# Will this change to a Trainium2 kernel pass its check?

The kernel runs 3 model parts in a row (gemma, jetmoe, whisper) on the 8 cores of one Trainium2 chip. It is written with Tile and Bass and kept as a source tree under src/, which a build step joins into one file. The check builds it, runs it in the instruction-level simulator with the race detector on, and compares the outputs with a reference. The source before the change passes.

## The change

~~~diff
--- a/src/common/plan.py
+++ b/src/common/plan.py
@@ -67,8 +67,8 @@
     "temp": _on("temp", 0, 3584),
     "w_mid": _on("slot5", 0, 18432),
     "w_up": _on("slot7", 0, 18432),
-    "w_down": _on("slot3", 0, 18432),
-    "memT": _on("slot9", 0, 16384),
+    "w_down": _on("slot9", 0, 16384),
+    "memT": _on("slot3", 0, 18432),
     "kv": _on("routed", 0, 16384),
     "land": _on("slot0", 0, 16384),
     "small": _on("slot2", 0, 8192),
@@ -132,6 +132,7 @@
         "self_pT": 6,
         "self_mix": 5,
         "memT": (0, 1),
+        "kv_beside_sums": (4, 1),
         "kv": (2, 3, 4),
         "kv_last": (6, 7),
         "columns": (5, 6),
--- a/src/jetmoe/config.py
+++ b/src/jetmoe/config.py
@@ -43,7 +43,9 @@
     + [(r, 4, 10, 6) for r in range(10, 22, 4)]
 )
 COMPLETE = (7, 9, 12, 12)
-SEND_BEHIND = 2 * N_PIECES + COMPLETE[1]
+FIRST = COMPLETE[1] + 1
+URGENT = 2 * N_PIECES + FIRST
+SEND_BEHIND = URGENT - 1
 def input_shard_spec():
     return {
         "w_gate": (EIGHT, None, None),
--- a/src/jetmoe/down.py
+++ b/src/jetmoe/down.py
@@ -3,7 +3,7 @@
 from src.common.steps import critical, step
 from src.common.types import ACT, BF16, DVE, N_CORES, P, ts
 from src.jetmoe.config import (
-    COMPLETE, CUT_BANKS, DOWN, DOWN_BANKS, GROUPS, LAST, NF, N_BANKS, N_GROUPS, N_PIECES, PER_BANK, SEND_BEHIND, SUMS, TB,
+    COMPLETE, CUT_BANKS, DOWN, DOWN_BANKS, FIRST, GROUPS, LAST, NF, N_BANKS, N_GROUPS, N_PIECES, PER_BANK, SEND_BEHIND, SUMS, TB,
     TURN_BANKS, WIN, in_batch,
 )
 from src.jetmoe.routed import slots_matmul
@@ -68,7 +68,6 @@
     i, at = in_batch(g)
     src, dst = k.bank[TURN_BANKS[g][u]][:].bitcast(BF16)[:, 0:width], k.y_send[i][:, u, at : at + width]
     step(getattr(k.nc, name), [(p.turned[g], u + 1)], lambda: copy(k.nc, (DVE, ACT)[u], dst, src), p.rows[g])
-FIRST = COMPLETE[1] + 1
 SHARED_BEHIND = {n: n - 1 for n in range(1, TB + 1)}
 TURN_BEHIND = COMPLETE[0] + 2
 def piece_slots(k, first, end):
@@ -76,10 +75,11 @@
 def down_section(k, p):
     b = k.bank
     done = {
+        (p.summed, 1): piece_slots(k, 0, 2),
         (p.sent, TB): [k.s_send, k.hs_all, k.wsd],
         (p.rows[0], 2): [k.y_send[0], b[0], b[1]],
         (p.rows[1], 2): [k.y_send[1], b[2], b[3], b[6], b[7], k.yw, k.const.ident],
-        (p.full[1], 1): [b[4], b[5], k.hid, *piece_slots(k, 0, FIRST)],
+        (p.full[1], 1): [b[4], b[5], k.hid, *piece_slots(k, 2, FIRST)],
     }
     with critical(k, "down", done):
         for n in range(FIRST):
--- a/src/jetmoe/order.py
+++ b/src/jetmoe/order.py
@@ -94,12 +94,12 @@
     place_send(k)
 def rows(k):
     down_section(k, k.p)
-    k.map.free("sg", "hs_all")
+    k.map.free("sg", "hs_all", "slot3", "slot4")
     shared_rows_exchange(k)
     k.arrivals = [send_rows(k, i) for i in range(LAST)]
 def last_rows(k):
     last_rows_section(k, k.p)
-    k.map.free(*(f"slot{i}" for i in range(RING)), "routed")
+    k.map.free(*(f"slot{i}" for i in range(RING) if i not in (3, 4)), "routed")
     k.arrivals.append(send_rows(k, LAST))
 def collect_first(k):
     for i in range(LAST):
--- a/src/schedule.py
+++ b/src/schedule.py
@@ -6,7 +6,7 @@
 from src.gemma.plan import place_output
 from src.gemma.order_mlp import down_tile, end as end_gemma, first_units, last_share, other_units
 from src.jetmoe.combine import store, sum_batch
-from src.jetmoe.config import D as D_JETMOE, EARLY, LAST, OWN, RING, TB, batch_columns
+from src.jetmoe.config import D as D_JETMOE, EARLY, LAST, OWN, RING, TB, URGENT, batch_columns
 from src.jetmoe.loads import load_gates, load_ring, weight_pieces
 from src.jetmoe.order import (
     begin_start, collect_first, end, fall_back, first_part, fourth_part, gate_projection, gather, last_rows, last_sums,
@@ -16,12 +16,12 @@
 from src.jetmoe.plan import add_slots, place_gates, place_last_bank, place_ring
 from src.jetmoe.route import load_slots_in_use
 from src.whisper.config import D as D_WHISPER
-from src.whisper.loads import load_first, load_second
+from src.whisper.loads import load_first, load_keys, load_second
 from src.whisper.order import (
-    background, before_x, first_norm, first_residual, mix, mlp_half as whisper_mlp, queries, scores, second_residual,
+    before_x, first_keys, first_norm, first_residual, mix, mlp_half as whisper_mlp, queries, scores, second_residual,
     self_attention, spread_vectors,
 )
-from src.whisper.plan import open_exchange, place_first, place_late, place_middle, place_small, place_x
+from src.whisper.plan import open_exchange, place_first, place_keys, place_late, place_middle, place_small, place_x
 def early_pieces(j, end, after=None):
     first = len(j.ring.slots)
     add_slots(j, end)
@@ -79,7 +79,7 @@
     j.map.free("keep", "temp")
     place_x(w)
     gate_projection(j, w.x_landing)
-    load_ring(j, RING, None)
+    load_ring(j, RING, URGENT)
     up_projection(j)
 def jetmoe_to_whisper(j, w):
     def hand_on(k, i):
@@ -89,9 +89,13 @@
             to_everyone(k.ex, w.x_landing, slice(cols.start, cols.start + n), k.near[i][0:OWN:TB, 0, 0:n])
     rows(j)
     place_first(w)
+    place_keys(w)
+    load_keys(w)
+    load_ring(j, URGENT, None)
     load_first(w)
     w.warm = Warm(w, j.warm.zeros)
     before_x(w)
+    first_keys(w, [j.bank[b] for b in j.map.banks("turned")[0]])
     for i in range(LAST):
         sum_batch(j, i)
         hand_on(j, i)
@@ -102,7 +106,6 @@
     load_second(w, handed_on)
     open_exchange(w)
     collect_first(j)
-    background(w)
 def whisper(j, w):
     place_small(w)
     first_norm(w, lambda: last_sums(j))
--- a/src/whisper/cross_kv.py
+++ b/src/whisper/cross_kv.py
@@ -1,11 +1,19 @@
 from itertools import count
 from src.common.matmul import accumulate, affine, copy, turn
-from src.common.types import ACT, ALU, BF16, DVE, P, ts
+from src.common.types import ACT, ALU, BF16, DVE, F32, P, ts
 from src.whisper.config import HF, NF, NK
 from src.whisper.prologue import vector_units
+def borrowed(tiles):
+    def place(what, shape, dtype, turn):
+        bank, (p, *dims) = tiles[turn % len(tiles)][:], shape
+        bank = bank if dtype == F32 else bank.bitcast(dtype)
+        if len(dims) == 1:
+            return bank[0:p, 0 : dims[0]]
+        return bank[0:p, 0 : dims[0] * dims[1]].rearrange("p (a c) -> p a c", a=dims[0])
+    return place
 def transpose(k, f, half):
     def unit():
-        pt = k.map.bank("memT", [P, 5, P], BF16, turn=half)
+        pt = k.psum("memT", [P, 5, P], BF16, half)
         k.last = turn(k.nc, k.const.ident, [(pt[:, a, :], k.mem[f][:, 5 * half + a :: NK]) for a in range(5)])
         dst = k.memT[:, 5 * half : 5 * half + 5, ts(f, P)]
         return lambda: copy(k.nc, (DVE, ACT)[half], dst, pt[:])
@@ -60,9 +68,9 @@
 def reads(name, pending):
     return pending[0] == "T" and name[0] != "T" and pending[1] == name[1]
 def kv_units(k):
-    k.kv_banks, turns = "kv", count()
+    turns = count()
     def bank(shape):
-        return k.map.bank(k.kv_banks, shape, turn=next(turns))
+        return k.psum(k.kv_banks, shape, F32, next(turns))
     units = vector_units(k, bank)
     for f in range(NF):
         v = v_frames(k, f, bank)
--- a/src/whisper/loads.py
+++ b/src/whisper/loads.py
@@ -2,16 +2,19 @@
 from src.whisper.config import NK, NM
 def vectors(k):
     first = [(k.rowsA[n : n + 1], s) for n, s in enumerate(("g_a", "b_a"))]
-    first += [(k.b_qkv[:, n], "b_" + s) for n, s in enumerate("qkv")] + [(k.b_ck[:], "b_ck")]
+    first += [(k.b_qkv[:, n], "b_" + s) for n, s in enumerate("qkv")]
     norms = [(k.rowsB[n : n + 1], s) for n, s in enumerate(("g_c", "b_c", "g_m", "b_m"))]
     rest = [(k.rowsO[n : n + 1], s) for n, s in enumerate(("b_o", "b_co", "b_down"))]
     rest += [(k.b_cv[:], "b_cv"), (k.b_cq[:], "b_cq")]
-    groups = (([k.rowsA, k.b_qkv, k.b_ck], first), ([k.rowsB], norms), ([k.rowsO, k.b_cv, k.b_cq], rest))
+    groups = (([k.rowsA, k.b_qkv], first), ([k.rowsB], norms), ([k.rowsO, k.b_cv, k.b_cq], rest))
     return [Load(tiles, [(dst, as_row(k.ins[s])) for dst, s in rows]) for tiles, rows in groups]
 def halves(tiles, src):
     return [whole(tile, src[:, 5 * n : 5 * n + 5]) for n, tile in enumerate(tiles)]
 def mem(k, f):
     return whole(k.mem[f], by_tile(k.ins["mem"])[:, f])
+def load_keys(k):
+    keys = [mem(k, 0), *halves(k.w_ck, by_partition(k.ins["w_ck"])), *(mem(k, f) for f in (1, 2, 3))]
+    k.stream.section("whisper_keys", [whole(k.b_ck, as_row(k.ins["b_ck"])), *keys])
 def load_first(k):
     w_qkv = [whole(w, by_partition(k.ins["w_" + s])) for w, s in zip(k.w_qkv, "qkv")]
     k.stream.section("whisper_first", [*vectors(k), *w_qkv])
@@ -21,12 +24,9 @@
     full = Load([k.w_oO], [(k.w_oO[:, 0::2], wo[0:128]), (k.w_oO[:, 1::2], wo[192:320])])
     middle = Load([k.w_oC], [(k.w_oC[:].rearrange("p q c -> p (q c)"), mid)])
     up_bias = Load([k.b_up], [(k.b_up[:], as_row(k.ins["b_up"]))])
-    keys = [mem(k, 0), *halves(k.w_ck, by_partition(k.ins["w_ck"])), mem(k, 1), mem(k, 2)]
-    k.stream.section("whisper_second", [*keys, full, middle, mem(k, 3), up_bias], after=after, window=[(3, 3)])
-def middle_loads(k):
-    w_cq = whole(k.w_cq, by_partition(k.ins["w_cq"]))
-    groups = [mem(k, 4), w_cq, mem(k, 5)], halves(k.w_cv, by_partition(k.ins["w_cv"]))
-    return [[piece for load in group for piece in load.pieces] for group in groups]
+    loads = [mem(k, 4), full, middle, mem(k, 5), whole(k.w_cq, by_partition(k.ins["w_cq"]))]
+    values = halves(k.w_cv, by_partition(k.ins["w_cv"]))
+    k.stream.section("whisper_second", [*loads, *values, up_bias], after=after, window=[(3, 3)])
 def late_loads(k):
     ins = k.ins
     wco = ins["w_co"][:, :].rearrange("(i r) c -> r i c", r=320)
--- a/src/whisper/order.py
+++ b/src/whisper/order.py
@@ -7,9 +7,9 @@
     cross_mix, cross_norm, cross_out, cross_q, cross_q_tiles, cross_qc_tile, cross_scores, cross_softmax,
     cross_spread, cross_transpose, fold_cq, spread_cq, swap_cq,
 )
-from src.whisper.cross_kv import kv_units, reads, swap_k, swap_v
+from src.whisper.cross_kv import borrowed, kv_units, reads, swap_k, swap_v
 from src.whisper.layer_norm import ln1_normalize, ln1_transpose
-from src.whisper.loads import late_loads, middle_loads
+from src.whisper.loads import late_loads
 from src.whisper.mlp import (
     down, exchange_partials, final_residual, fold_up, gather_output, mlp, reduce_columns, store,
 )
@@ -25,16 +25,19 @@
 def spread_vectors(k):
     feature_columns(k, k.rowsA, k.lnA, k.map.bank("ln_rows", [P, NK, 2]))()
     qkv_bias(k)
-def background(k):
+def first_keys(k, banks):
+    k.kv_banks, k.psum = "kv_beside_sums", borrowed(banks)
     k.bg = Background(k, kv_units(k), reads)
-    k.late = late_loads(k)
-    k.middle = middle_loads(k)
+    k.bg.run("T00 T01 k_bias K00 T10 T11 K01 K10 K11")
+    k.bg.settle()
+    k.psum = k.map.bank
 def first_norm(k, meanwhile):
     ln1_normalize(k)
-    k.bg.run("T00 T01")
-    k.warm(3, 4)
+    k.bg.run("T20 T21")
+    k.bg.settle()
+    k.warm(2, 4)
     ln1_transpose(k)
-    meanwhile()
+    k.bg.run("K20 K21")
     out = residual_columns(k)
     project_qkv(k, 0)
     project_qkv(k, 1)
@@ -42,58 +45,58 @@
     evacuate_qk(k)
     swap_c(k)
     project_qkv(k, 2)
+    meanwhile()
+    k.kv_banks = "kv"
 def self_attention(k):
-    run = k.bg.run
+    run, k.bg.loads = k.bg.run, late_loads(k)
     self_transposes(k)
     self_scores(k, 0)
     self_scores(k, 1)
     evacuate_v(k)
-    run("k_bias K00a K01a")
-    k.warm(2, 0)
+    run("T30 T31 M0")
+    k.warm(1, 0)
     self_softmax(k, 0)
     self_softmax(k, 1)
     self_mix_transpose(k, (0, 1))
     k.warm(1, 0)
     self_mix_o(k)
     gather_mix_o(k)
-    run("K00b")
+    run("K30")
     self_transposes_c(k)
-    run("T10")
+    run("T40")
     self_scores(k, 2)
-    run("T11")
+    run("T41")
     self_softmax(k, 2)
-    run("K01b T20")
+    run("K31 T50")
     self_mix_transpose(k, (2,))
     k.warm(1, 4)
     self_mix_c(k)
     gather_mix_c(k)
     row_tables(k)
     clear_middle_head(k)
-    run("K10 K11 T21")
-    k.stream.behind(k.middle[0], k.last)
+    run("T51 M2 K40")
+    k.bg.settle()
+    swap_k(k, 0, 4)
 def first_residual(k):
     run = k.bg.run
-    run("M0 own K20")
+    run("own K41")
     k.res1 = residual(k, "residual", k.xb, 4, 0, "res1")
-    o_projection(k, lambda: run("K21 T30"), lambda: run("T31"))
-    k.stream.behind(k.middle[1], k.sums_sent)
+    o_projection(k, lambda: run("K50"), lambda: run("K51"))
 def queries(k):
     bg = k.bg
-    bg.run("norms K30")
-    bg.run("T40 K31")
+    bg.run("norms M4 v_bias")
+    bg.settle()
+    swap_k(k, 4, 6)
     fold_cq(k)
-    bg.loads += k.late
-    bg.run("T41 M2")
+    bg.run("V00 V01")
     spread_cq(k)
-    bg.run("K40")
-    swap_k(k, 0, 4)
-    bg.run("T50 T51 K41")
+    bg.run("V10")
     cross_q(k)
-    bg.run("K50 K51 M4 v_bias", load=False)
+    bg.run("V11", load=False)
     swap_cq(k)
     cross_q_tiles(k)
     bg.settle()
-    swap_k(k, 4, 6)
+    swap_v(k, 0, 2)
     k.kv_banks = "kv_last"
     k.res2 = residual(k, "residual2", k.x1f, 5, 2, "res2", more=6)
 def value(k, f, load=True):
@@ -101,9 +104,6 @@
     k.bg.settle()
     swap_v(k, f, f + 1)
 def scores(k):
-    k.bg.run("V00 V01 V10 V11")
-    k.bg.settle()
-    swap_v(k, 0, 2)
     cross_scores(k, 0)
     cross_qc_tile(k)
     cross_softmax(k, 0)
--- a/src/whisper/plan.py
+++ b/src/whisper/plan.py
@@ -34,6 +34,9 @@
     k.xn = m.tile("temp", "xn", [T, D])
     k.qk = m.tile("temp", "qk", [T, 2, CW])
     k.v = m.tile("temp", "v", [T, CW])
+def place_keys(k):
+    k.memT = k.map.tile("memT", "memT", [P, NK, HF])
+    k.kn = k.map.tile("memT", "kn", [P, 2 * HF])
 def place_middle(k):
     m = k.map
     k.mem += [m.tile("w_mid", f"mem{f}", [P, D]) for f in (4, 5)]
@@ -45,8 +48,6 @@
     k.b_up = m.tile("w_up", "b_up", [1, UP])
     k.w_down = m.tile("w_down", "w_down", [P, NM, D])
     k.P = [m.tile(region, f"P{j}", [120, 2 * HF]) for j, region in enumerate(("w_up", "w_down"))]
-    k.memT = m.tile("memT", "memT", [P, NK, HF])
-    k.kn = m.tile("kv", "kn", [P, 2 * HF])
     k.vn = m.tile("kv", "vn", [P, NF, 320])
     k.kco = m.tile("kv", "kco", [P, HF])
 def place_small(k):
~~~

## Review

The diff swaps the regions of w_down and memT and adds the bank group kv_beside_sums in src/common/plan.py, so the placement table decides which bytes and PSUM banks two live tiles could share. Which regions and offsets does src/common/plan.py set around the first of these hunks, and who else lies in slot3 and slot9?

~~~text
$ cat -n src/common/plan.py | sed -n '40,119p'
40	    "early": (_GEMMA["work"][0] + 16896, 5504),
41	    "gates": _GEMMA["gates"],
42	    "route": (_GEMMA["h2"][0], 4512),
43	    "hidden": (_GEMMA["h2"][0], 3200),
44	    "zeros": (_GEMMA["wr"][0] + 8192, 1024),
45	    "hs_all": (_GEMMA["hid3"][0] + 16384, 11264),
46	    "arrive": (_GEMMA["h2"][0], 8192),
47	    "near": (_GEMMA["h2"][0] + 8192, 10240),
48	    "xT": (_GEMMA["w0"][0], 16384),
49	    "routed": (_GEMMA["w0"][0], 16384),
50	    "rows": (_GEMMA["w0"][0] + 16384, 16256),
51	    "sg": (_GEMMA["rows"][0], 14784),
52	    "temp": (_GEMMA["mine"][0], 3584),
53	    "keep": _GEMMA["keep"],
54	    "send": (_GEMMA["work"][0], 8192),
55	    "dense_a": (_GEMMA["hid3"][0] + 16384, 11264),
56	    "dense_b": (_GEMMA["rows"][0], 11264),
57	    "dense_w": (_GEMMA["h2"][0], 18432),
58	}
59	def _on(name, offset, size):
60	    return (_JETMOE[name][0] + offset, size)
61	_WHISPER = {
62	    "x": (_end(_JETMOE, "temp"), 2560),
63	    "load1": _on("sg", 0, 18432),
64	    "load2": _on("hs_all", 0, 11264),
65	    "load3": _on("shared", 8192, 8704),
66	    "keep": _on("keep", 0, 4288),
67	    "temp": _on("temp", 0, 3584),
68	    "w_mid": _on("slot5", 0, 18432),
69	    "w_up": _on("slot7", 0, 18432),
70	    "w_down": _on("slot3", 0, 18432),
71	    "memT": _on("slot9", 0, 16384),
72	    "kv": _on("routed", 0, 16384),
73	    "land": _on("slot0", 0, 16384),
74	    "small": _on("slot2", 0, 8192),
75	    "residual": _on("early", 0, 5504),
76	    "late1": _on("rows", 0, 12288),
77	    "residual2": _on("rows", 12288, 3968),
78	    "late2": _on("arrive", 0, 8192),
79	}
80	PLAN = {"all": _ALL, "gemma": _GEMMA, "jetmoe": _JETMOE, "whisper": _WHISPER}
81	BANKS = {
82	    "gemma": {
83	        "xT": (0, 1, 6),
84	        "k": 2,
85	        "v": 3,
86	        "q": (4, 5),
87	        "rot": 7,
88	        "scores": 6,
89	        "pT": 1,
90	        "mix": 7,
91	        "g_a2": 0,
92	        "g_m2": 2,
93	        "y": (2, 3),
94	        "row_y": 1,
95	        "row_x": 7,
96	        "row_z": 0,
97	        "sum_y": 0,
98	        "sum_x": 6,
99	        "sum_z": 0,
100	        "x1T": 0,
101	        "r2": 6,
102	        "w_gate": (4, 2),
103	        "w_up": (5, 3),
104	        "w_gate_section": (0, 2, 4),
105	        "w_up_section": (1, 3, 5),
106	        "y2": (6, 7),
107	    },
108	    "jetmoe": {
109	        "route": 5,
110	        "weigh": 4,
111	        "all": tuple(range(N_BANKS)),
112	        "x_turned": (6, 0),
113	        "shared": (0, 0, 6, 0),
114	        "shared_turned": (6, 7),
115	        "shared_rows": (6, 7),
116	        "gathered": (1, 2, 3, 4, 5, 7),
117	        "dense": (1, 2, 3, 6),
118	        "cut": ({"vector": 0, "scalar": 1}, {"vector": 2, "scalar": 3}, {"vector": 4}, {"scalar": 5}),
119	        "turned": ((6, 7), (6, 7), (6, 7), (6, 7)),
~~~

Lines 70 and 71 show w_down on slot3 with 18432 bytes and memT on slot9 with 16384, and the diff swaps the two places; the banks of memT and kv lie below line 119, and the turned entry there names banks 6 and 7 for each group. Which whisper users does the table give banks 0, 1, 4, 6 and 7, which the diff now takes earlier for memT, kv_beside_sums and the borrowed tiles?

~~~text
$ cat -n src/common/plan.py | sed -n '119,180p'
119	        "turned": ((6, 7), (6, 7), (6, 7), (6, 7)),
120	        "sums": ({"vector": 0, "scalar": 1}, {"vector": 2, "scalar": 3}, {"vector": 2}, {"scalar": 3}),
121	    },
122	    "whisper": {
123	        "ln_rows": 5,
124	        "b_qkv": 4,
125	        "hT": (7, 5),
126	        "x_own": 4,
127	        "qk": 6,
128	        "v": 7,
129	        "qkT": 5,
130	        "qkcT": 7,
131	        "self_scores": (6, 5, 7),
132	        "self_pT": 6,
133	        "self_mix": 5,
134	        "memT": (0, 1),
135	        "kv": (2, 3, 4),
136	        "kv_last": (6, 7),
137	        "columns": (5, 6),
138	        "gram": 7,
139	        "cq_rows": 0,
140	        "cq_gb": 5,
141	        "cq": 7,
142	        "cqT": 7,
143	        "cqcT": 5,
144	        "cross_scores": (0, 3),
145	        "cross_pT": (0, 1, 3, 4),
146	        "norm": 0,
147	        "cross_mix": (2, 5),
148	        "upgb": 4,
149	        "x2T": 7,
150	        "up": (0, 1, 2, 3, 4),
151	        "spread3": 6,
152	        "down": (7, 5, 0),
153	        "reduce": 4,
154	    },
155	}
~~~

The diff removes background from src/whisper/order.py and adds first_keys, which runs T00 to K11 through borrowed banks 6 and 7 before the sums of the first batches. In which order do first_norm and self_attention run those units beside their own steps?

~~~text
$ cat -n src/whisper/order.py | sed -n '1,75p'
1	from src.common.order import Background, look_back
2	from src.common.spread import feature_columns
3	from src.common.types import P
4	from src.whisper.columns import co_projection, o_projection, residual
5	from src.whisper.config import NK
6	from src.whisper.cross_attn import (
7	    cross_mix, cross_norm, cross_out, cross_q, cross_q_tiles, cross_qc_tile, cross_scores, cross_softmax,
8	    cross_spread, cross_transpose, fold_cq, spread_cq, swap_cq,
9	)
10	from src.whisper.cross_kv import kv_units, reads, swap_k, swap_v
11	from src.whisper.layer_norm import ln1_normalize, ln1_transpose
12	from src.whisper.loads import late_loads, middle_loads
13	from src.whisper.mlp import (
14	    down, exchange_partials, final_residual, fold_up, gather_output, mlp, reduce_columns, store,
15	)
16	from src.whisper.prologue import clear_middle_head, constants, core_registers, qkv_bias, residual_columns, row_tables
17	from src.whisper.self_attn import (
18	    evacuate_qk, evacuate_v, gather_mix_c, gather_mix_o, project_qkv, self_mix_c, self_mix_o, self_mix_transpose,
19	    self_scores, self_softmax, self_transposes, self_transposes_c, swap_c,
20	)
21	def before_x(k):
22	    k.nc.scalar.preload_act_table_set("natural_log_exp_and_others")
23	    constants(k)
24	    core_registers(k)
25	def spread_vectors(k):
26	    feature_columns(k, k.rowsA, k.lnA, k.map.bank("ln_rows", [P, NK, 2]))()
27	    qkv_bias(k)
28	def background(k):
29	    k.bg = Background(k, kv_units(k), reads)
30	    k.late = late_loads(k)
31	    k.middle = middle_loads(k)
32	def first_norm(k, meanwhile):
33	    ln1_normalize(k)
34	    k.bg.run("T00 T01")
35	    k.warm(3, 4)
36	    ln1_transpose(k)
37	    meanwhile()
38	    out = residual_columns(k)
39	    project_qkv(k, 0)
40	    project_qkv(k, 1)
41	    out()
42	    evacuate_qk(k)
43	    swap_c(k)
44	    project_qkv(k, 2)
45	def self_attention(k):
46	    run = k.bg.run
47	    self_transposes(k)
48	    self_scores(k, 0)
49	    self_scores(k, 1)
50	    evacuate_v(k)
51	    run("k_bias K00a K01a")
52	    k.warm(2, 0)
53	    self_softmax(k, 0)
54	    self_softmax(k, 1)
55	    self_mix_transpose(k, (0, 1))
56	    k.warm(1, 0)
57	    self_mix_o(k)
58	    gather_mix_o(k)
59	    run("K00b")
60	    self_transposes_c(k)
61	    run("T10")
62	    self_scores(k, 2)
63	    run("T11")
64	    self_softmax(k, 2)
65	    run("K01b T20")
66	    self_mix_transpose(k, (2,))
67	    k.warm(1, 4)
68	    self_mix_c(k)
69	    gather_mix_c(k)
70	    row_tables(k)
71	    clear_middle_head(k)
72	    run("K10 K11 T21")
73	    k.stream.behind(k.middle[0], k.last)
74	def first_residual(k):
75	    run = k.bg.run
~~~

Line 28 of src/whisper/order.py and lines 134 and 135 of plan.py show the old background and banks: 0 and 1 for memT, 2 to 4 for kv, while line 120 of plan.py gives sums banks 0 to 3. The diff frees slot3 and slot4 early. What sizes and addresses do the slots have, and which other regions cover them?

~~~text
$ cat -n src/common/plan.py | sed -n '1,40p'
1	SBUF_BYTES = 212_832
2	BANK_BYTES = 2048
3	N_BANKS = 8
4	def _stack(base, sizes):
5	    spans = {}
6	    for name, size in sizes.items():
7	        spans[name] = (base, size)
8	        base += size
9	    return spans
10	def _end(spans, name):
11	    return sum(spans[name])
12	_GEMMA = _stack(
13	    0,
14	    {
15	        "hid0": 18432,
16	        "hid1": 18432,
17	        "hid2": 18432,
18	        "hid3": 18432,
19	        "wo": 9216,
20	        "h2": 18432,
21	        "wr": 9216,
22	        "w0": 24576,
23	        "w1": 24576,
24	        "w2": 24576,
25	        "work": 22400,
26	        "keep": 4288,
27	        "gates": 256,
28	    },
29	)
30	_ALL = {"const": (_end(_GEMMA, "gates"), 1568)}
31	_GEMMA["w1_down"] = (_GEMMA["w1"][0], 8064)
32	_GEMMA["rows"] = (_GEMMA["w2"][0], 18432)
33	_GEMMA["mine"] = (_end(_GEMMA, "rows"), 4736)
34	def _slots(*places):
35	    spans = [(_GEMMA[name][0] + offset + 8192 * i, 8192) for name, offset, count in places for i in range(count)]
36	    return {f"slot{i}": span for i, span in enumerate(spans)}
37	_JETMOE = {
38	    **_slots(("w1", 8064, 2), ("wr", 0, 1), ("hid0", 0, 2), ("hid1", 0, 2), ("hid2", 0, 2), ("hid3", 0, 2)),
39	    "shared": (_GEMMA["work"][0], 16896),
40	    "early": (_GEMMA["work"][0] + 16896, 5504),
~~~

Lines 34 to 38 of plan.py put slot3 and slot4 at bytes 0 to 16384 of hid0 and slot9 with slot10 at bytes 0 to 16384 of hid3, so memT on slot3 fills the 18432 bytes of hid0 (line 15). The diff makes URGENT from N_PIECES and FIRST. What are RING, N_PIECES and COMPLETE, so which ring pieces likely lie in slots 3 and 4?

~~~text
$ cat -n src/jetmoe/config.py | sed -n '1,50p'
1	from src.common.matmul import Accumulators
2	from src.common.plan import BANKS
3	from src.common.types import EIGHT, N_CORES, P
4	T = 512
5	TB = T // P
6	D = 2048
7	ND = D // P
8	E = 8
9	F = 2816
10	NF = F // P
11	FS = 1408
12	FSL = FS // N_CORES
13	FSA, FSB = P, FSL - P
14	FSJ = FSL // 16
15	DSL = D // N_CORES
16	OWN = T // N_CORES
17	QOWN = OWN // TB
18	EPS = 1e-5
19	CAP = 168
20	WIN = 32
21	STRIDE = 170
22	PER_BANK = 3
23	SUMS = Accumulators(PER_BANK, CAP, STRIDE)
24	N_BANKS = 8
25	UNIT = 2048
26	PIECE = 2 * UNIT
27	N_PIECES = ND * F // PIECE
28	BLOCKS_PER_PIECE = PIECE // P
29	RING = 11
30	EARLY = 5
31	BLOCKS_BEFORE = 11
32	GROUPS = ((0, 6), (6, 4), (10, 3), (13, 3))
33	N_GROUPS = len(GROUPS)
34	DOWN_BANKS = ((0, 3), (3, 3), (6, 2), (8, 2), (10, 3), (13, 3))
35	CUT_BANKS, TURN_BANKS, SUM_BANKS = (BANKS["jetmoe"][name] for name in ("cut", "turned", "sums"))
36	BATCHES = ((0,), (1,), (2, 3))
37	LAST = 2
38	IN_SBUF = (2, 4, 8)
39	DOWN = (
40	    [(r, 2, 0, 16) for r in range(0, 10, 2)]
41	    + [(r, 4, 0, 6) for r in range(10, 22, 4)]
42	    + [(r, 6, 6, 4) for r in range(10, 22, 6)]
43	    + [(r, 4, 10, 6) for r in range(10, 22, 4)]
44	)
45	COMPLETE = (7, 9, 12, 12)
46	SEND_BEHIND = 2 * N_PIECES + COMPLETE[1]
47	def input_shard_spec():
48	    return {
49	        "w_gate": (EIGHT, None, None),
50	        "w_up": (EIGHT, None, None),
~~~

RING is 11, N_PIECES is 16 times 2816 over 4096, thus 11, and FIRST is 10, so URGENT is 32: by ring order down pieces 3 and 4 likely sit in slots 3 and 4, and pieces 11 and 12 in slots 0 and 1. After which matmuls does p.full count in src/jetmoe/down.py, and do later groups read pieces 0 to 4 again?

~~~text
$ cat -n src/jetmoe/down.py | sed -n '14,93p'
14	    b, slot = down_place(blk)
15	    return slots_matmul(
16	        k, SUMS.one(k.bank[b:], slot), w, k.hid[:, fb, :],
17	        first=fb == 0, start=fb == 0 and slot == 0, stop=fb == NF - 1,
18	    )
19	def down_order(n):
20	    _, rows, col, cols = DOWN[n]
21	    groups = [GROUPS[g] for g in range(N_GROUPS) if COMPLETE[g] == n]
22	    spans = [range(first - col, first - col + count) for first, count in groups] or [range(cols)]
23	    return [(a, c) for span in spans for a in range(rows) for c in span]
24	def see_hidden(k, p, banks):
25	    if banks > p.seen:
26	        k.nc.tensor.wait_ge(p.upped, banks)
27	        p.seen = banks
28	def down_pieces(k, p, pieces):
29	    for n in pieces:
30	        row, _, col, cols = DOWN[n]
31	        piece = k.ring.take(k.nc.tensor, 2 * N_PIECES + n)
32	        order = down_order(n)
33	        ends = {sum(GROUPS[g]) - 1: p.full[g] for g in range(N_GROUPS) if COMPLETE[g] == n}
34	        for a, c in order:
35	            fb, blk = row + a, col + c
36	            need = max(down_place(blk)[0], fb // PER_BANK) + 1
37	            see_hidden(k, p, need)
38	            mm = down_matmul(k, piece[:, ts(a * cols + c, P)], fb, blk)
39	            sems = [ends[blk]] if fb == NF - 1 and blk in ends else []
40	            p.signal(mm, *(sems + [p.freed] * ((a, c) == order[-1])))
41	def cut_windows(k, p, g, name):
42	    if name not in CUT_BANKS[g]:
43	        return
44	    nc, b = k.nc, CUT_BANKS[g][name]
45	    at, n = DOWN_BANKS[b]
46	    getattr(nc, name).wait_ge(p.full[g], 1)
47	    sums = SUMS.of_bank(k.bank[b], n)
48	    for c in range(N_CORES):
49	        src = sums[:, :, bass.ds(k.start_of[c], WIN)].rearrange("p a (u r) -> p a u r", u=2)
50	        dst = k.yw[:, at : at + n, :, c, :]
51	        last = nc.vector.tensor_copy(dst, src) if name == "vector" else nc.scalar.copy(dst, src)
52	    last.then_inc(p.cut[g], 1)
53	def turn_windows(k, p, g):
54	    nc, ident = k.nc, k.const.ident
55	    first, n = GROUPS[g]
56	    nc.tensor.wait_ge(p.cut[g], len(CUT_BANKS[g]))
57	    if g == 0:
58	        nc.tensor.wait_ge(p.sent, TB)
59	    elif TURN_BANKS[g] == TURN_BANKS[g - 1]:
60	        nc.tensor.wait_ge(p.rows[g - 1], 2)
61	    for u, b in enumerate(TURN_BANKS[g]):
62	        tb = k.bank[b][:].bitcast(BF16)
63	        for a in range(n):
64	            mm = nc.tensor.transpose(tb[:, ts(a, P)], k.yw[:, first + a, u].rearrange("p s r -> p (s r)"), ident[:])
65	            p.signal(mm, *[p.turned[g]] * (a == n - 1))
66	def copy_rows(k, p, g, name):
67	    u, width = ("vector", "scalar").index(name), GROUPS[g][1] * P
68	    i, at = in_batch(g)
69	    src, dst = k.bank[TURN_BANKS[g][u]][:].bitcast(BF16)[:, 0:width], k.y_send[i][:, u, at : at + width]
70	    step(getattr(k.nc, name), [(p.turned[g], u + 1)], lambda: copy(k.nc, (DVE, ACT)[u], dst, src), p.rows[g])
71	FIRST = COMPLETE[1] + 1
72	SHARED_BEHIND = {n: n - 1 for n in range(1, TB + 1)}
73	TURN_BEHIND = COMPLETE[0] + 2
74	def piece_slots(k, first, end):
75	    return k.ring.holding(2 * N_PIECES + first, 2 * N_PIECES + end)
76	def down_section(k, p):
77	    b = k.bank
78	    done = {
79	        (p.sent, TB): [k.s_send, k.hs_all, k.wsd],
80	        (p.rows[0], 2): [k.y_send[0], b[0], b[1]],
81	        (p.rows[1], 2): [k.y_send[1], b[2], b[3], b[6], b[7], k.yw, k.const.ident],
82	        (p.full[1], 1): [b[4], b[5], k.hid, *piece_slots(k, 0, FIRST)],
83	    }
84	    with critical(k, "down", done):
85	        for n in range(FIRST):
86	            down_pieces(k, p, [n])
87	            if n in SHARED_BEHIND:
88	                see_hidden(k, p, N_BANKS)
89	                shared_down_products(k, p, SHARED_BEHIND[n])
90	            if n == TURN_BEHIND:
91	                turn_windows(k, p, 0)
92	        turn_windows(k, p, 1)
93	        take_shared_rows(k, p)
~~~

Lines 82, 85 to 93 show down_section taking pieces 0 to 9 once each on nc.tensor before p.full[1] frees slots 3 and 4; the diff's early wait on p.summed is not decided there. first_keys runs kv_units through borrowed banks 6 and 7. Which tiles, engines and order do transpose, the K units and v_frames use in src/whisper/cross_kv.py?

~~~text
$ cat -n src/whisper/cross_kv.py | sed -n '1,80p'
1	from itertools import count
2	from src.common.matmul import accumulate, affine, copy, turn
3	from src.common.types import ACT, ALU, BF16, DVE, P, ts
4	from src.whisper.config import HF, NF, NK
5	from src.whisper.prologue import vector_units
6	def transpose(k, f, half):
7	    def unit():
8	        pt = k.map.bank("memT", [P, 5, P], BF16, turn=half)
9	        k.last = turn(k.nc, k.const.ident, [(pt[:, a, :], k.mem[f][:, 5 * half + a :: NK]) for a in range(5)])
10	        dst = k.memT[:, 5 * half : 5 * half + 5, ts(f, P)]
11	        return lambda: copy(k.nc, (DVE, ACT)[half], dst, pt[:])
12	    return unit
13	def k_heads(k, f, n, bank):
14	    cell = {}
15	    dst, bias = k.kn[:, HF * n + 128 * f : HF * n + 128 * f + 128], k.b_ckf[:, n : n + 1]
16	    cols = slice(192 * n, 192 * n + 128)
17	    def multiply(half):
18	        pairs = [(k.w_ck[half][:, a, cols], k.memT[:, 5 * half + a, ts(f, P)]) for a in range(5)]
19	        k.last = accumulate(k.nc, cell["ps"][:], pairs, first=half == 0, last=half == 1)
20	    def first():
21	        cell["ps"] = bank([P, P])
22	        multiply(0)
23	    def second():
24	        multiply(1)
25	        ps = cell["ps"]
26	        if n == 0:
27	            return lambda: k.nc.vector.tensor_scalar(out=dst, in0=ps[:], scalar1=bias, scalar2=None, op0=ALU.add)
28	        return lambda: affine(k.nc, ACT, dst, ps[:], 1.0, bias)
29	    def whole():
30	        first()
31	        return second()
32	    return first, second, whole
33	def k_middle(k, f, bank):
34	    def unit():
35	        ps = bank([P, P])
36	        for a in range(NK):
37	            for b in range(2):
38	                k.nc.tensor.matmul(
39	                    ps[64 * b : 64 * b + 64, :], lhsT=k.w_ck[a // 5][:, a % 5, 128:192],
40	                    rhs=k.memT[:, a, ts(f + b, P)], start=a == 0, stop=a == NK - 1,
41	                )
42	        def out():
43	            for b in range(2):
44	                half = slice(64 * b, 64 * b + 64)
45	                affine(k.nc, ACT, k.kco[0:64, ts(f + b, P)], ps[half, :], 1.0, k.b_ckf[half, 2:3])
46	        return out
47	    return unit
48	def v_frames(k, f, bank):
49	    cell = {}
50	    def pairs(half):
51	        return [(k.memT[:, 5 * half + a, ts(f, P)], k.w_cv[half][:, a, :]) for a in range(5)]
52	    def first():
53	        cell["ps"] = bank([P, 320])
54	        k.last = accumulate(k.nc, cell["ps"][:], pairs(0), last=False)
55	    def second():
56	        ps = cell["ps"]
57	        k.last = accumulate(k.nc, ps[:], pairs(1), first=False)
58	        return lambda: k.nc.vector.tensor_tensor(out=k.vn[:, f, :], in0=ps[:], in1=k.b_cvb[:], op=ALU.add)
59	    return first, second
60	def reads(name, pending):
61	    return pending[0] == "T" and name[0] != "T" and pending[1] == name[1]
62	def kv_units(k):
63	    k.kv_banks, turns = "kv", count()
64	    def bank(shape):
65	        return k.map.bank(k.kv_banks, shape, turn=next(turns))
66	    units = vector_units(k, bank)
67	    for f in range(NF):
68	        v = v_frames(k, f, bank)
69	        for n in range(2):
70	            units[f"T{f}{n}"] = transpose(k, f, n)
71	            for part, unit in zip(("a", "b", ""), k_heads(k, f, n, bank)):
72	                units[f"K{f}{n}{part}"] = unit
73	            units[f"V{f}{n}"] = v[n]
74	        if f % 2 == 0:
75	            units[f"M{f}"] = k_middle(k, f, bank)
76	    return units
77	def swap_k(k, lo, hi):
78	    at = slice(128 * lo, 128 * hi)
79	    def moves(par):
80	        other = (1 - par) * HF
~~~

Lines 13 to 32 of cross_kv.py show K units with a slice of k.b_ckf taken when the unit is made and copies, which read that bias, handed back for later; with two borrowed tiles, a copy emitted after the next writer of its own bank would lose values. Where in src does Background define the delay, and where are b_ckf and p.summed placed and counted?

~~~text
$ grep -rnE 'look_back|self\.pending|b_ckf|\.summed|"hs_all"|def settle|def run\(|reads\(|"shared"|k\.mem =|w_ck =|\.behind\(|last_sums|class Background' src
src/jetmoe/shared.py:6:    return k.bank[k.map.banks("shared")[b]]
src/jetmoe/shared.py:54:        p.signal(mm, *[p.summed] * (j == FSJ - 1))
src/jetmoe/shared.py:58:        step(k.nc.scalar, [(p.summed, b + 1)], lambda: k.nc.scalar.copy(rows, place), p.sent)
src/jetmoe/order.py:97:    k.map.free("sg", "hs_all")
src/jetmoe/order.py:107:def last_sums(k):
src/jetmoe/order.py:112:def settle(k):
src/jetmoe/plan.py:12:    k.ws = m.tile("shared", "ws", [P, 2, ND, FSL])
src/jetmoe/plan.py:13:    k.wsd = m.tile("shared", "wsd", [P, FSJ, DSL])
src/jetmoe/plan.py:51:    k.hs_all = m.tile("hs_all", "hs_all", [P, FSJ, T])
src/jetmoe/plan.py:64:    k.map.free("shared")
src/jetmoe/routed.py:29:    def run(self, order, before=()):
src/whisper/cross_kv.py:15:    dst, bias = k.kn[:, HF * n + 128 * f : HF * n + 128 * f + 128], k.b_ckf[:, n : n + 1]
src/whisper/cross_kv.py:45:                affine(k.nc, ACT, k.kco[0:64, ts(f + b, P)], ps[half, :], 1.0, k.b_ckf[half, 2:3])
src/whisper/cross_kv.py:60:def reads(name, pending):
src/whisper/prologue.py:60:        return lambda: copy(nc, DVE, k.b_ckf[:], ps[:])
src/whisper/order.py:1:from src.common.order import Background, look_back
src/whisper/order.py:73:    k.stream.behind(k.middle[0], k.last)
src/whisper/order.py:79:    k.stream.behind(k.middle[1], k.sums_sent)
src/whisper/order.py:133:    k.stream.behind(k.bg.loads, k.sums_sent)
src/whisper/order.py:144:    look_back(k.nc, [k.x_landing, *k.w_qkv, *k.w_ck, *k.mem[:4], k.w_oO, k.w_oC, k.rowsB, k.rowsO, k.b_up])
src/whisper/order.py:145:    look_back(k.nc, [*k.landing, k.hid, k.y3])
src/whisper/plan.py:10:    k.w_ck = [m.tile("load1", f"w_ck{n}", [P, 5, 320]) for n in range(2)]
src/whisper/plan.py:15:    k.mem = [m.tile("load2", f"mem{f}", [P, D]) for f in range(4)]
src/whisper/plan.py:29:    k.b_ckf = m.tile("keep", "b_ckf", [P, 3], F32)
src/schedule.py:2:from src.common.order import Warm, look_back
src/schedule.py:12:    begin_start, collect_first, end, fall_back, first_part, fourth_part, gate_projection, gather, last_rows, last_sums,
src/schedule.py:71:    look_back(g.nc, [g.out_all[NT - 1]])
src/schedule.py:108:    first_norm(w, lambda: last_sums(j))
src/common/order.py:3:def run(steps, count=None):
src/common/order.py:17:def look_back(nc, tiles):
src/common/order.py:32:class Background:
src/common/order.py:35:        self.evacuate, self.pending = None, ""
src/common/order.py:37:    def run(self, names, load=True):
src/common/order.py:39:            assert not self.pending or not self.needs(name, self.pending), (name, self.pending)
src/common/order.py:42:            self.evacuate, self.pending = after, name
src/common/order.py:44:                self.k.stream.behind([self.loads.pop(0)], self.k.last)
src/common/order.py:45:    def settle(self):
src/common/order.py:48:        self.evacuate, self.pending = None, ""
src/common/plan.py:39:    "shared": (_GEMMA["work"][0], 16896),
src/common/plan.py:45:    "hs_all": (_GEMMA["hid3"][0] + 16384, 11264),
(45 lines in all)
~~~

The delay is in Background, src/common/order.py lines 32 to 48; b_ckf sits in region keep and its copy is prologue.py line 60. kv_beside_sums names bank 4, which plan.py line 126 gives to x_own, and the diff settles nothing between K20 K21 and residual_columns. When does Background emit a held copy, so which of K20 and K21 is still unread when x_own takes bank 4?

~~~text
$ cat -n src/common/order.py | sed -n '1,72p'
1	from concourse import mybir
2	from src.common.types import P
3	def run(steps, count=None):
4	    while count is None or count > 0:
5	        try:
6	            next(steps)
7	        except StopIteration:
8	            return
9	        if count is not None:
10	            count -= 1
11	def start_after(tc, what, earlier, reason="keep bulk loads out of the exchange's way"):
12	    data = mybir.DependencyInfo(mybir.DependencyClass.Sync, mybir.DependencyReason.DATA)
13	    tc.add_manual_dep(what, earlier.ins.name, data, reason=reason)
14	def ignore(tc, later, earlier, reason):
15	    for one in earlier:
16	        tc.declare_no_dep(later.ins, one.ins, reason=reason)
17	def look_back(nc, tiles):
18	    nc.sync.keepalive_nop([nc.sync.lower_ap(tile[:]) for tile in tiles])
19	WIDTH = 512
20	def make_zeros(k, region):
21	    zeros = k.map.tile(region, "zeros", [P, WIDTH])
22	    k.nc.vector.memset(zeros[:], 0.0)
23	    return zeros
24	class Warm:
25	    def __init__(self, k, zeros, place=None):
26	        self.k, self.zeros = k, zeros
27	        self.place = place or (lambda bank: k.map.bank(bank, [P, WIDTH]))
28	    def __call__(self, count, bank):
29	        out, zeros = self.place(bank), self.zeros
30	        for _ in range(count):
31	            self.k.nc.tensor.matmul(out[:], zeros[:, 0:P], zeros[:], start=True, stop=True)
32	class Background:
33	    def __init__(self, k, units, needs):
34	        self.k, self.units, self.needs = k, units, needs
35	        self.evacuate, self.pending = None, ""
36	        self.loads = []
37	    def run(self, names, load=True):
38	        for name in names.split():
39	            assert not self.pending or not self.needs(name, self.pending), (name, self.pending)
40	            after = self.units.pop(name)()
41	            self.settle()
42	            self.evacuate, self.pending = after, name
43	            if self.loads and load:
44	                self.k.stream.behind([self.loads.pop(0)], self.k.last)
45	    def settle(self):
46	        if self.evacuate:
47	            self.evacuate()
48	        self.evacuate, self.pending = None, ""
~~~

Lines 40 to 42 of src/common/order.py emit a unit before the copy of the unit ahead of it, so K21's copy is still held back while residual_columns runs. The turn counter of cross_kv.py line 63 decides its bank, and K00, K01, K10 and K11 each take one turn. How many turns does k_bias take in src/whisper/prologue.py, and when is the x_own bank taken?

~~~text
$ cat -n src/whisper/prologue.py | sed -n '14,93p'
14	        setattr(k, name, value)
15	def constants(k):
16	    nc = k.nc
17	    nc.gpsimd.memset(k.mask[:], 0.0)
18	    select(nc, k.mask[:], ALU.is_ge, MASKED, 0, 1, -1)
19	    nc.vector.memset(k.second[:, 0:1], 0.0)
20	    nc.vector.memset(k.second[:, 1:2], 1.0)
21	    nc.vector.memset(k.eps[:], EPS)
22	    for t in (k.QA, k.QB, k.QC):
23	        nc.vector.memset(t[:], 0.0)
24	    with nc.allow_low_precision("sums of one 1 and zeros"):
25	        by_row = k.const.ident[:].rearrange("p (r s) -> p s r", s=16)
26	        nc.vector.tensor_reduce(out=k.every16[:], in_=by_row, axis=AX, op=ALU.add)
27	def clear_middle_head(k):
28	    for t in (k.kco, k.kcr):
29	        k.nc.gpsimd.memset(t[64:128, :], 0.0)
30	def row_tables(k):
31	    nc = k.nc
32	    nc.gpsimd.memset(k.sel[:], 1.0)
33	    nc.gpsimd.memset(k.tok[:], 0.0)
34	    nc.gpsimd.memset(k.tokC[:], 0.0)
35	    for j, n in enumerate((NA, NB)):
36	        select(nc, k.sel[:, j, 0:64], ALU.is_ge, 0.0, n - 1, -1, 0)
37	        select(nc, k.sel[:, j, 64:128], ALU.is_ge, 0.0, -n, 1, 0)
38	        cols = k.tok[:, j, 0:NA] if j == 0 else k.tok[:, j, NA:T]
39	        select(nc, cols, ALU.not_equal, 1.0, 0, 1, -1)
40	        select(nc, cols, ALU.not_equal, 1.0, -n, 1, -1)
41	    select(nc, k.tokC[:], ALU.not_equal, 1.0, -2 * NB, 1, -1)
42	def qkv_bias(k):
43	    ps = k.map.bank("b_qkv", [T, 3, CW])
44	    spread_row(k, ps[:], k.b_qkv[:])
45	    copy(k.nc, ACT, k.b_qkvb[:], ps[:])
46	def own_columns(k, m):
47	    return bass.ds(k.col0 + m, CW // 2, 2)
48	def residual_columns(k):
49	    pt = k.map.bank("x_own", [80, 2, T], BF16)
50	    turn(k.nc, k.const.ident, [(pt[:, m, :], k.x[:, own_columns(k, m)]) for m in range(2)])
51	    return lambda: copy(k.nc, DVE, k.xb[:], pt[:])
52	def vector_units(k, bank):
53	    nc = k.nc
54	    def k_bias():
55	        ps = bank([P, 3])
56	        for n in range(2):
57	            gather_columns(k, ps[:, n : n + 1], k.b_ck[:, 192 * n : 192 * n + 128])
58	        for lo in (0, 64):
59	            gather_columns(k, ps[lo : lo + 64, 2:3], k.b_ck[:, 128:192])
60	        return lambda: copy(nc, DVE, k.b_ckf[:], ps[:])
61	    def norms():
62	        return feature_columns(k, k.rowsB, k.lnB, bank([P, NK, 4]))
63	    def own():
64	        ps = bank([80, 2, 7])
65	        for m in range(2):
66	            product(nc, ps[:, m, 0:4], k.rowsB[:, own_columns(k, m)], k.const.ident[:4, :4])
67	            gather_columns(k, ps[:, m, 4:7], k.rowsO[:, m::2])
68	        return lambda: copy(nc, DVE, k.own[:], ps[:])
69	    def v_bias():
70	        ps = bank([P, 320])
71	        spread_row(k, ps[:], k.b_cv[:])
72	        return lambda: copy(nc, ACT, k.b_cvb[:], ps[:])
73	    return dict(k_bias=k_bias, norms=norms, own=own, v_bias=v_bias)
~~~

k_bias takes one turn (line 55), so K20 is turn 5 and K21 turn 6; of the pair (4, 1) an even turn would be bank 4, the bank that residual_columns takes at line 49 while K21's copy is still pending. Does map.bank choose by turn modulo the tuple, and what does it do to the bank's older tile; which lines in src/common define that?

~~~text
$ grep -rnE 'def (bank|banks|tile|free|_free|release|place|take|_take|open|close)\b|turn[ ,)%=]|\.release|\.free\(|free_tile|tile_pool|self\.(live|held|psum|bank|tiles|open|owner|spans|owners)|class Map|class .*Map' src/common
src/common/handover.py:4:    return [tile[:].rearrange("p r c -> p (r c)")[:, 0:width] for tile in tiles]
src/common/registers.py:6:    return values
src/common/registers.py:9:        self.nc, self.held = nc, {}
src/common/registers.py:11:        if queue not in self.held:
src/common/registers.py:12:            self.held[queue] = queue.partition_id()
src/common/registers.py:13:        return self.held[queue]
src/common/registers.py:21:    return {
src/common/arena.py:9:    return -(-size // _ALIGN) * _ALIGN
src/common/arena.py:12:        self.sbuf, self.psum = sbuf, psum
src/common/arena.py:15:        self.bank_tiles = 0
src/common/arena.py:24:        return self.claims[key]
src/common/arena.py:25:    def tile(self, layer, region, name, shape, dtype):
src/common/arena.py:32:        return self.sbuf.tile(list(shape), dtype, name=f"{layer}_{name}", offset=start + used)
src/common/arena.py:33:    def bank(self, layer, bank, shape, dtype, name):
src/common/arena.py:35:        self.bank_tiles += 1
src/common/arena.py:36:        return self.psum.tile(list(shape), dtype, name=f"{layer}_{name}_{self.bank_tiles}", offset=bank * BANK_BYTES)
src/common/arena.py:40:    def tile(self, region, name, shape, dtype=BF16):
src/common/arena.py:41:        return self.arena.tile(self.layer, region, name, shape, dtype)
src/common/arena.py:43:        return {name: self.tile(region, name, *spec) for name, *spec in specs}
src/common/arena.py:44:    def free(self, *regions):
src/common/arena.py:47:    def banks(self, what):
src/common/arena.py:48:        return BANKS[self.layer][what]
src/common/arena.py:49:    def bank(self, what, shape, dtype=F32, turn=0):
src/common/arena.py:51:        bank = bank[turn % len(bank)] if isinstance(bank, tuple) else bank
src/common/arena.py:52:        return self.arena.bank(self.layer, bank, shape, dtype, what)
src/common/spread.py:4:    return product(k.nc, out, k.const.ones[0:1, 0 : out.shape[0]], row)
src/common/spread.py:7:    return product(k.nc, out, rows, k.const.ident[0:n, 0:n])
src/common/spread.py:14:    return product(k.nc, out, k.const.ones32[:], values)
src/common/spread.py:19:    return lambda: copy(k.nc, DVE, cols[:], ps[:])
src/common/spread.py:22:        self.k, self.diag, self.out_tile, self.bank, self.ps = k, diag, out, bank, []
src/common/spread.py:33:        self.ps.append(k.map.bank(self.bank, [P, self.n]))
src/common/stream.py:12:    return ap.rearrange(f"(p k) {rest} -> p k {rest}", p=P)
src/common/stream.py:15:    return ap.rearrange(f"(t p) {rest} -> p t {rest}", p=P)
src/common/stream.py:17:    return ap.rearrange("(o n) -> o n", o=1)
src/common/stream.py:19:    return Load([tile], [(tile[:, i : i + step], src[:, i : i + step]) for i in range(0, tile.shape[1], step)])
src/common/stream.py:21:    return Load([tile], [(tile[:], src)])
src/common/stream.py:27:        self.turn = 0
src/common/stream.py:30:            sem = self.turns[self.turn % N_SEMS]
src/common/stream.py:31:            self.turn += 1
src/common/order.py:23:    return zeros
(103 lines in all)
~~~

src/common/arena.py line 51 chooses by turn modulo the tuple, so K21 at turn 6 takes bank 4, and line 36 makes a new PSUM tile at that offset with no free. The printed lines leave open what Tile does then. What do the docs say about a tile allocated over an older one whose last read is emitted later: a wait, a refusal or a stale read?

~~~text
$ grep -rnE '[Dd]eadlock|releas(e|ed|es) .*(tile|slot|last)|(tile|slot).*releas(e|ed|es)|overlap.*(tile|offset)|(tile|offset).*overlap|last (use|access|read)' docs
(library or docs, not printed)
~~~

By 02-tile.md line 48, the first write of a tile placed by offset is held back until earlier-written tiles on those bytes are no longer used. src/common/arena.py line 51 gives turn 6 bank 4, also x_own's bank. Does the check stop on that wait of x_own for K21, or does scheduling move the copy forward?

## Verdict

1. The change runs the key units earlier, through borrowed banks 6 and 7, then K20 and K21 through kv_beside_sums (4, 1); memT moves to slots 3 and 4.
2. Slots: hid0 has 18432 bytes, so memT does not reach slot5. Down pieces 3 and 4 lie there by ring order; down.py lines 82 to 86 take pieces 0 to 9 once before p.full[1]. Pieces 0 and 1 precede shared product 0 (line 87), whose p.summed is signalled in shared.py line 54. The slots are likely sound.
3. Borrowed banks: Background (src/common/order.py lines 40 to 42) emits a unit before the previous copy. With k_bias at turn 0, each unit in first_keys takes the bank other than that of the pending copy. So this leaves no doubt about the borrowed banks.
4. Bank 4 weighs most. k_bias, K00, K01, K10, K11 take turns 0 to 4, K20 takes 5 (bank 1), K21 takes 6 (bank 4, arena.py line 51). K21's copy on ACT stays pending: the next run is T30 in self_attention. Meanwhile residual_columns writes x_own in bank 4 (plan.py line 126, prologue.py line 49).
5. Before, kv used banks 2 to 4, and no K unit was pending at residual_columns. Now x_own's first write waits for K21's reader, written on ACT after the scalar copy of last_sums, whose matmuls follow x_own on nc.tensor: a cycle.
6. Open: the queue order of whisper_keys and the late loads, and whether the scheduler may reorder ACT.

Forecast: deadlock.

## The check

~~~text
tile_stack_gemma_jetmoe_whisper_b.py: 50 modules, 3269 lines
E   concourse.bass_interp.DeadlockException: Deadlock detected!
E   Tile whisper_x_own_123_8059 (needed by I-8060, InstMatmult from src/common/matmul.py:28) is waiting for a slot of tag 'offset=8192 bytes=2048 bufs=1 align_bytes=32' of pool 'psum' (bufs=1); all of that tag's slots are held by whisper_kv_beside_sums_122_8047.
E   If the tiles on a line above must be live at the same time, raise bufs= for their tag or give some of them another tag.
E   If tiles on the same bytes must be live at the same time, give one of them other bytes, for example with offset= or a larger ring window.
Core 0 deadlocked waiting for tile slot whisper_x_own_123_8059 (space=PSUM, bytes=262144, tag=Some("offset=8192 bytes=2048 bufs=1 align_bytes=32_psum_98")) in I-8060
(cores stuck: [0]; every core's waits and its program are in check.log)
1 failed
~~~

## Finding the cause

x_own waits for the PSUM slot at offset 8192, bank 4, held by a kv_beside_sums tile. Reversing the pair would put K20, turn 5, on bank 4 and K21, turn 6, on bank 1, and last_sums runs while K21 is pending. Which bank users does src name, and may any before T31 need bank 1?

~~~text
$ grep -rnE 'SUM_BANKS|kv_beside_sums|map\.bank\(|def last_sums|warm\(|kv_banks' src
src/jetmoe/config.py:35:CUT_BANKS, TURN_BANKS, SUM_BANKS = (BANKS["jetmoe"][name] for name in ("cut", "turned", "sums"))
src/jetmoe/overflow.py:95:    k.warm(FETCH_PAD, k.map.banks("dense")[0])
src/jetmoe/route.py:41:    k.route_ps = k.map.bank("route", [P, 512])
src/jetmoe/order.py:107:def last_sums(k):
src/jetmoe/plan.py:48:    k.bank[0] = k.map.bank("all", [P, 512])
src/jetmoe/combine.py:5:from src.jetmoe.config import BATCHES, CAP, E, GROUPS, IN_SBUF, OWN, QOWN, SUM_BANKS, TB, WIN, batch_columns, in_batch
src/jetmoe/combine.py:33:    width, (_, at) = GROUPS[g][1] * P // len(SUM_BANKS[g]), in_batch(g)
src/jetmoe/combine.py:34:    for n, (name, b) in enumerate(SUM_BANKS[g].items()):
src/whisper/cross_attn.py:11:    rows = k.map.bank("cq_rows", [2, CW])
src/whisper/cross_attn.py:20:    ps = k.map.bank("cq_gb", [T, 2, CW])
src/whisper/cross_attn.py:26:    ps = k.map.bank("cq", [T, CW])
src/whisper/cross_attn.py:33:    pt = k.map.bank("cqT", [P, T], BF16)
src/whisper/cross_attn.py:40:    ptc = k.map.bank("cqcT", [64, TC])
src/whisper/cross_attn.py:44:    s = k.map.bank("cross_scores", [120, 3, 512], turn=j)
src/whisper/cross_attn.py:63:    pp = k.map.bank("cross_pT", [P, 6, 120], BF16, turn=2 * j + g)
src/whisper/cross_attn.py:82:    so = k.map.bank("norm", [P, T + TC])
src/whisper/cross_attn.py:89:        k.oT = k.map.bank("cross_mix", [P, T])
src/whisper/cross_attn.py:90:        k.oC = k.map.bank("cross_mix", [64, TC], turn=1)
src/whisper/cross_kv.py:73:        return k.psum(k.kv_banks, shape, F32, next(turns))
src/whisper/prologue.py:43:    ps = k.map.bank("b_qkv", [T, 3, CW])
src/whisper/prologue.py:49:    pt = k.map.bank("x_own", [80, 2, T], BF16)
src/whisper/mlp.py:11:        k.upgb_ps = k.map.bank("upgb", [P, NM, 2])
src/whisper/mlp.py:19:    ups = [k.map.bank("up", [P, T], turn=m) for m in range(NM)]
src/whisper/mlp.py:57:    dn = [k.map.bank("down", [P, hi - lo, T], turn=b) for b, (lo, hi) in enumerate(PARTS)]
src/whisper/mlp.py:82:    pt = k.map.bank("x2T", [T, 2, 80])
src/whisper/mlp.py:89:    ps = k.map.bank("reduce", [T, CW])
src/whisper/order.py:26:    feature_columns(k, k.rowsA, k.lnA, k.map.bank("ln_rows", [P, NK, 2]))()
src/whisper/order.py:29:    k.kv_banks, k.psum = "kv_beside_sums", borrowed(banks)
src/whisper/order.py:38:    k.warm(2, 4)
src/whisper/order.py:49:    k.kv_banks = "kv"
src/whisper/order.py:57:    k.warm(1, 0)
src/whisper/order.py:61:    k.warm(1, 0)
src/whisper/order.py:72:    k.warm(1, 4)
src/whisper/order.py:100:    k.kv_banks = "kv_last"
src/whisper/order.py:121:    k.warm(1, 6)
src/whisper/order.py:125:    k.warm(1, 6)
src/whisper/order.py:129:    k.warm(6, 6)
src/whisper/order.py:131:    co_projection(k, lambda: k.warm(2, 3))
src/whisper/order.py:135:    k.warm(4, 6)
src/whisper/order.py:141:    k.warm(6, 5)
(73 lines in all)
~~~

x_own is taken at prologue.py line 49, and SUM_BANKS is used in combine.py lines 33 and 34, whose last batch covers groups 2 and 3, banks 2 and 3 in plan.py line 120. The printed lines show no bank 1 user between K21 and T31. Does the pair (1, 4) let the build order the kernel and the outputs match?

The message names x_own, written by a matmul, waiting for bank 4 (offset 8192), held by a kv_beside_sums tile. k_bias, K00, K01, K10 and K11 take turns 0 to 4 of the one counter in kv_units, so K20 is turn 5 and K21 turn 6. The change's pair (4, 1) gives turn 6 bank 4 (arena.py line 51). Background emits a unit's copy after the next unit or at a settle; after K20 K21 no settle comes first, and the next unit is T30 in self_attention. residual_columns comes before it and takes bank 4 for x_own, so the slot is freed only by a copy written later. Reversed, K20 has bank 4 and is copied out once K21 is emitted, and K21 waits in bank 1, where the next tile is T31's, emitted after K21's copy.

~~~diff
--- a/src/common/plan.py
+++ b/src/common/plan.py
@@ -132,7 +132,7 @@
         "self_pT": 6,
         "self_mix": 5,
         "memT": (0, 1),
-        "kv_beside_sums": (4, 1),
+        "kv_beside_sums": (1, 4),
         "kv": (2, 3, 4),
         "kv_last": (6, 7),
         "columns": (5, 6),
~~~

The build should no longer stop at x_own, since bank 4 is copied out before residual_columns, and the run should likely pass with matching outputs. The remaining doubt is the order of whisper_keys and the late loads on the queues, which printed lines did not settle.

~~~text
tile_stack_gemma_jetmoe_whisper_b.py: 50 modules, 3269 lines
E   AssertionError: tile_critical(done=...) (traced at src/jetmoe/down.py:84): the body adds 4 to Sem189 (summed), but done= lists 1
1 failed
~~~

The build passed x_own; the outputs were not reached: tile_critical at down.py line 84 now says that its body adds 4 to summed while done= lists 1. The change's key (p.summed, 1) set that off. Which instructions in src/jetmoe/shared.py signal p.summed, and how many times?

~~~text
$ cat -n src/jetmoe/shared.py | sed -n '36,75p'
36	def shared_gather(k):
37	    nj = P // 16
38	    return [
39	        k.ex.everyone(
40	            k.hs_all[:, js, :], src, tracked=True, repeat="R (j i) f -> S (R i) j f", sizes={"j": js.stop - js.start}
41	        )
42	        for src, js in ((k.hsT[:, 0, :], slice(0, nj)), (k.hsT[0:FSB, 1, :], slice(nj, FSJ)))
43	    ]
44	def shared_down_place(k, b):
45	    banks = k.map.banks("shared_rows")
46	    return k.bank[banks[b % len(banks)]][:, 0:DSL]
47	def shared_down_products(k, p, b):
48	    if b > 1:
49	        k.nc.tensor.wait_ge(p.sent, b - 1)
50	    for j in range(FSJ):
51	        mm = k.nc.tensor.matmul(
52	            shared_down_place(k, b), k.hs_all[:, j, ts(b, P)], k.wsd[:, j, :], start=j == 0, stop=j == FSJ - 1,
53	        )
54	        p.signal(mm, *[p.summed] * (j == FSJ - 1))
55	def take_shared_rows(k, p):
56	    for b in range(TB):
57	        rows, place = k.s_send[:, b, :], shared_down_place(k, b)
58	        step(k.nc.scalar, [(p.summed, b + 1)], lambda: k.nc.scalar.copy(rows, place), p.sent)
59	def shared_rows_exchange(k):
60	    sx = k.sx[0:OWN, :].rearrange("m (r f) -> m r f", r=N_CORES)
61	    k.ex.everyone(sx, k.s_send[:], tracked=True, rearrange="R (S i) b f -> S (i b) R f").wait()
~~~

The message sets the 4 that the body adds against the 1 in done=, and the number of tile batches TB is 4 (src/jetmoe/config.py lines 4 and 5). Which lines in lib/concourse hold that assertion?

~~~text
$ grep -rnE 'the body adds|done= lists|done=' lib/concourse
(library or docs, not printed)
~~~

shared.py lines 50 to 54 signal summed once per batch on nc.tensor, and SHARED_BEHIND has shared_down_products run for each of the TB batches, so the total is 4; the grep did not show the assertion. How does critical in src/common/steps.py pass done= on?

~~~text
$ grep -rnE 'def critical|done\b|tile_critical|p\.summed|def signal|def step\b|\(p\.[a-z]+(\[[0-9a-zA-Z]+\])?, [A-Z0-9a-z]+\):' src
src/jetmoe/dispatch.py:48:        done = k.nc.vector.scalar_tensor_tensor(
src/jetmoe/dispatch.py:52:            done.then_inc(signal, 1)
src/jetmoe/dispatch.py:54:            ignore(k.tc, done, k.squares, "the slots' scales come from the squares already")
src/jetmoe/down.py:77:    done = {
src/jetmoe/down.py:78:        (p.summed, 1): piece_slots(k, 0, 2),
src/jetmoe/down.py:79:        (p.sent, TB): [k.s_send, k.hs_all, k.wsd],
src/jetmoe/down.py:80:        (p.rows[0], 2): [k.y_send[0], b[0], b[1]],
src/jetmoe/down.py:81:        (p.rows[1], 2): [k.y_send[1], b[2], b[3], b[6], b[7], k.yw, k.const.ident],
src/jetmoe/down.py:82:        (p.full[1], 1): [b[4], b[5], k.hid, *piece_slots(k, 2, FIRST)],
src/jetmoe/down.py:84:    with critical(k, "down", done):
src/jetmoe/down.py:101:    done = {
src/jetmoe/down.py:102:        (p.rows[3], 2): [k.y_send[LAST], k.yw, k.const.ident, b[6], b[7]],
src/jetmoe/down.py:103:        (p.full[3], 1): [k.hid, *piece_slots(k, FIRST, len(DOWN))],
src/jetmoe/down.py:104:        (p.cut[2], 1): [b[4]],
src/jetmoe/down.py:105:        (p.cut[3], 1): [b[5]],
src/jetmoe/down.py:107:    with critical(k, "last_rows", done):
src/jetmoe/shared.py:54:        p.signal(mm, *[p.summed] * (j == FSJ - 1))
src/jetmoe/shared.py:58:        step(k.nc.scalar, [(p.summed, b + 1)], lambda: k.nc.scalar.copy(rows, place), p.sent)
src/jetmoe/routed.py:82:    done = {(p.started, 1): [k.hid, *k.bank, *slots], (p.upped, N_BANKS): [k.sg, k.hT]}
src/jetmoe/routed.py:83:    with critical(k, "up", done):
src/whisper/mlp.py:58:    done = {
src/whisper/mlp.py:73:    with critical(k, "whisper_down", done):
src/gemma/mlp.py:30:    done = {
src/gemma/mlp.py:38:    with critical(k, f"gate_up{n}", done):
src/common/stream.py:28:    def _listed(self, load, counts, done):
src/common/stream.py:33:            done.setdefault((sem, counts[sem]), []).extend(load.tiles)
src/common/stream.py:36:        counts, done, queue = {}, {}, []
src/common/stream.py:39:                queue.extend(self._listed(load, counts, done))
src/common/stream.py:41:                done.setdefault((self.began, 1), []).extend(load.listed())
src/common/stream.py:44:        with critical(self, name, done) as section:
src/common/stream.py:47:            if (self.began, 1) in done:
src/common/steps.py:2:def critical(k, name, done):
src/common/steps.py:3:    return k.tc.tile_critical(name=name, done={key: [as_ap(tile) for tile in tiles] for key, tiles in done.items()})
src/common/steps.py:4:def step(engine, waits, issue, raises=None):
src/common/steps.py:7:    done = issue()
src/common/steps.py:8:    return done if raises is None else done.then_inc(raises, 1)
~~~

The result showed critical passing its keys unchanged to tile_critical (src/common/steps.py line 3), with (p.summed, 1) at down.py line 78, while shared.py line 54 signals summed for each batch. The products of batch b follow piece b + 1 on nc.tensor. Does the total TB satisfy the section and let the kernel build, run and match?

The assertion names the section down at src/jetmoe/down.py line 84: its body adds 4 to summed, and the change's new key lists 1. shared_down_products raises p.summed on its last matmul (shared.py line 54), once for each of the TB = 4 batches. SHARED_BEHIND puts batches 0 to 3 after pieces 1 to 4, so the first count follows pieces 0 and 1, but the check refused 1 as the sole listed count where the body adds 4. With the total TB, pieces 0 and 1 are handed on when the products behind piece 4 end. The same engine, nc.tensor, took both pieces before, and p.full[1] comes with piece 9, so done= still hands the slots on earlier than with p.full[1].

~~~diff
--- a/src/jetmoe/down.py
+++ b/src/jetmoe/down.py
@@ -75,7 +75,7 @@
 def down_section(k, p):
     b = k.bank
     done = {
-        (p.summed, 1): piece_slots(k, 0, 2),
+        (p.summed, TB): piece_slots(k, 0, 2),
         (p.sent, TB): [k.s_send, k.hs_all, k.wsd],
         (p.rows[0], 2): [k.y_send[0], b[0], b[1]],
         (p.rows[1], 2): [k.y_send[1], b[2], b[3], b[6], b[7], k.yw, k.const.ident],
~~~

The section down should be accepted, because the listed count equals the 4 that its body adds. The kernel should then likely build and pass; the order of whisper_keys, the late loads and the last ring pieces on the queues has not been read, so another wait could still appear there.

~~~text
tile_stack_gemma_jetmoe_whisper_b.py: 50 modules, 3269 lines
Relative error of output 0 in the simulator: 7.878e-03
Relative error of output 1 in the simulator: 8.921e-03
Relative error of output 2 in the simulator: 1.002e-02
1 passed
~~~

The fix was run again with one part left out at a time (lines of the changed kernel):
- src/common/plan.py:135: needed; without it: E   concourse.bass_interp.DeadlockException: Deadlock detected!
- src/jetmoe/down.py:78: needed; without it: E   AssertionError: tile_critical(done=...) (traced at src/jetmoe/down.py:84): the body adds 4 to Sem189 (summed), but done= lists 1

## Why

The build stopped in Tile's scheduler: x_own waited for PSUM bank 4, held by a kv_beside_sums tile. That tile is K21's, since turn 6 of the counter in kv_units takes bank 4 from (4, 1). Background emits K21's copy after T30, while residual_columns writes x_own before that. With (1, 4) in src/common/plan.py this deadlock was gone. A second fault then showed: done= in src/jetmoe/down.py listed 1 for summed, while the body adds 4. With TB the check passed; leaving out either edit brought its failure back.

The deadlock verdict held; the first try failed on step 2, which called the slots likely sound and overlooked that total of 4.

Before the change and in the passing version, the copy that Background held across residual_columns read bank 1; in the version that deadlocked it read x_own's bank 4.

Read before the verdict: src/common/plan.py:40-119, src/common/plan.py:119-180, src/whisper/order.py:1-75, src/common/plan.py:1-40, src/jetmoe/config.py:1-50, src/jetmoe/down.py:14-93, src/whisper/cross_kv.py:1-80, src/common/order.py:1-72, src/whisper/prologue.py:14-93.
